# Will this change to a Trainium2 kernel pass its check?

The kernel runs 3 model parts in a row (eva02, sana, gemma270) on the 8 cores of one Trainium2 chip. It is written with Tile and Bass and kept as a source tree under src/, which a build step joins into one file. The check builds it, runs it in the instruction-level simulator with the race detector on, and compares the outputs with a reference. The source before the change passes.

## The change

~~~diff
--- a/src/eva02/attend.py
+++ b/src/eva02/attend.py
@@ -60,6 +60,9 @@
 def run(m, L):
     peaks.whole(m, L, 0, (0, 2))
     peaks.half(m, L, 1, 0, (4, 5))
+    for tile in (2, 3):
+        qkv.project_v(m, L, tile)
+    qkv.keep_v(m, L, 0, m.act)
     qkv.project(m, L, "q", 4, 5, 6, 7)
     qkv.correct(m, L, "q", 1)
     rope.products_beside(m, L, "q", 1, 0)
@@ -70,10 +73,11 @@
         qkv.project_v(m, L, tile)
     peaks.join(m, L, 1)
     peaks.half(m, L, 2, 0, (5, 4))
+    scores(m, L, 1)
     for tile in (6, 7):
         qkv.project_v(m, L, tile)
-    qkv.keep_v(m, L, 1, m.act)
-    L.early_free = [L.v_done]
+    qkv.keep_v(m, L, 1, m.dve)
+    L.early_free = [L.v_done, L.products_at["q", 1][1]]
     m.stream.done("e_qkv", L.v_done)
     L.mixT_at = []
     for tile in range(TILES):
@@ -83,7 +87,7 @@
                 peaks.join(m, L, tile + 1)
             if tile + 2 < TILES:
                 peaks.half(m, L, tile + 2, 0)
-        scores(m, L, s + 1)
+            scores(m, L, s + 1)
         if tile == 1:
             rope.combine(m, L, "q", 1, peaks.next_bank(L), m.act)
         values(m, L, s)
--- a/src/eva02/layer.py
+++ b/src/eva02/layer.py
@@ -36,28 +36,27 @@
     qkv.project(m, L, "k", 3)
     norm_in.token_parts(m, L, 0)
     rope.over_std(m, L, 0, dve)
-    norm_in.stats(m, L, 5, 6)
+    norm_in.stats(m, L, 5, 6, 7)
     norm_in.turn_token_parts(m, L, 0, 6, act)
     norm_in.turn(m, L, 5, act)
     rope.tables(m, L, 0, (6, 7), (act, act))
-    cols.turn(7)
     qkv.project(m, L, "k", 4)
     norm_in.turn(m, L, 6, act)
+    qkv.project(m, L, "k", 5)
+    norm_in.turn(m, L, 7, act)
+    norm_in.join(m, L, 1)
+    norm_in.scale(m, L, "v", pool, strided)
     norm_in.weight_sums(m, L, "qk", strided, 7)
     qkv.project(m, L, "q", 0, 1)
+    cols.turn(6)
     norm_in.weight_parts(m, L, "qk", cols, 7)
-    norm_in.stats(m, L, 7)
-    qkv.project(m, L, "k", 5)
-    norm_in.turn(m, L, 7, act)
+    qkv.project(m, L, "k", 6)
     norm_in.turn_weight_parts(m, L, "qk", 7, act)
-    norm_in.join(m, L, 1)
-    norm_in.scale(m, L, "v", pool, strided)
+    norm_in.token_parts(m, L, 1)
+    rope.over_std(m, L, 1, dve)
     qkv.project(m, L, "q", 2, 3)
-    qkv.project(m, L, "k", 6)
     for n in "kq":
         qkv.correct(m, L, n, 0)
-    norm_in.token_parts(m, L, 1)
-    rope.over_std(m, L, 1, dve)
     qkv.project(m, L, "k", 7)
     norm_in.turn_token_parts(m, L, 1, 6, act)
     norm_in.weight_sums(m, L, "v", strided, 7)
@@ -68,15 +67,12 @@
     norm_in.turn_weight_parts(m, L, "v", 1, act)
     rope.products(m, L, "q", 0, 1)
     rope.combine(m, L, "k", 0, 3, act)
+    rope.products(m, L, "k", 1, 2)
     for tile in (0, 1):
         qkv.project_v(m, L, tile)
-    rope.products(m, L, "k", 1, 2)
     rope.combine(m, L, "q", 0, 5, act)
-    for tile in (2, 3):
-        qkv.project_v(m, L, tile)
     rope.combine(m, L, "k", 1, 4, act)
     m.preload("Exp")
-    qkv.keep_v(m, L, 0, act)
 def rest(m, L, cols, rows, with_half, meanwhile):
     clear_old(m, L)
     marks = project.project(m, L, rows)
--- a/src/schedule.py
+++ b/src/schedule.py
@@ -51,19 +51,18 @@
         hello = m.exchange.hello(E.arm_at["k", 1])
         attend.run(m, E)
         m.preload("Silu")
-        m.stream.issue(upto="e_o2")
-        tokens.load_own(m, E)
-        rows.load(m.sp, ROWS)
-        scols.load(m.sp)
-        gcols.load(m.sp)
+        small = [lambda: rows.load(m.sp, ROWS), lambda: scols.load(m.sp), lambda: gcols.load(m.sp), lambda: tokens.load_own(m, E)]
+        for load, upto in zip(small, ("e_gate0", "e_up0", "e_gate1", "e_up1")):
+            m.stream.issue(upto=upto)
+            load()
         m.stream.issue(upto=m.stream.loads[14].name)
         m.sp.wait(hello)
+        load_cache(m, G, "k", E.early_free)
         project.trade(m, E)
         scols.turn(3)
         gcols.turn(4)
         turn_keys = lambda groups, banks, lane=m.act: [cache.turn_keys(m, G, n, bank, lane) for n, bank in zip(groups, banks)]
-        beside_norm = lambda i: i and turn_keys((0, 1, 2, 3), (2, 3, 7, 2))
-        load_cache(m, G, "k", [E.recv_at, *E.early_free])
+        beside_norm = lambda i: turn_keys(*(((0, 1, 2), (4, 5, 6)), ((3, 4, 5), (2, 3, 7)))[i])
         eva02.rest(m, E, cols, rows, lambda half, mark: norm_in.moments(m, S, half, mark), beside_norm)
         load_cache(m, G, "v", [E.recv_at, E.own_free])
         m.stream.issue(upto="s_up0")
@@ -72,9 +71,9 @@
         there = []
         def beside_norm():
             there.append(m.exchange.to_first("y0", y0_all, E.y, E.y_at))
-            turn_keys((4, 5, 6), (6, 0, 1))
+            turn_keys((6, 7), (6, 0))
         def beside_state():
-            turn_keys((7, 8, 9), (4, 5, 6), m.dve)
+            turn_keys((8, 9), (4, 5), m.dve)
             gemma_tables.build(m, G, gcols)
         sana.to_norm(m, S, scols, rows, beside_norm, beside_state)
         m.stream.issue()
~~~

## Review

This read is to find out how src/schedule.py orders loads, trades, cache turns and waits before the change.

~~~text
$ cat -n src/schedule.py | sed -n '1,80p'
1	from concourse import mybir
2	from src.common import consts, order
3	from src.common.arena import Shelf
4	from src.common.exchange import Exchange
5	from src.common.machine import Machine
6	from src.common.stream import Stream
7	from src.eva02 import attend, layer as eva02, project, tokens
8	from src.eva02.plan import Plan as EvaPlan, loads as eva_loads
9	from src.gemma270 import cache, layer as gemma, tables as gemma_tables
10	from src.gemma270.plan import Plan as GemmaPlan, cols as gemma_cols, load_cache, loads as gemma_loads
11	from src.sana import layer as sana, norm_in
12	from src.sana.plan import Plan as SanaPlan, loads as sana_loads
13	EVA_COLS = [("eva02_g_m", 8), ("eva02_b_m", 8), ("eva02_g_hid", 11), ("eva02_b_hid", 11), ("eva02_b_q", 1), ("eva02_b_k", 1), ("eva02_b_v", 1)]
14	SANA_COLS = [("sana_g_a", 9), ("sana_b_a", 9), ("sana_g_m", 9), ("sana_b_m", 9), ("sana_b_q", 9), ("sana_b_mup", 12)]
15	ROWS = [("eva02_b_gate", 0, 0), ("sana_b_o", 0, 1344), ("eva02_b_up", 32, 0), ("sana_b_mdown", 32, 1344)]
16	ROWS += [("sana_b_k", 64, 0), ("sana_b_v", 64, 1152), ("eva02_b_o", 96, 0), ("eva02_b_down", 96, 1024)]
17	def store(nc, pid, out, sent, own, a=0, b=128):
18	    if a == 0:
19	        nc.sync.dma_start(out=order.blocks(out[:, :])[0], in_=own)
20	    target = out[:, :].rearrange("(p s) d -> p s d", s=8)
21	    source = sent.rearrange("(s p) d -> p s d", s=8)
22	    nc.sync.dma_start(out=target[a:b, 1:8], in_=source[a:b, 1:8], cond=pid == 0)
23	def program(tc, ins, outs):
24	    nc = tc.nc
25	    y0_all = nc.dram_tensor("y0_all", [1024, 1024], outs[0].dtype)[:, :]
26	    y1_all = nc.dram_tensor("y1_all", [1024, 1152], outs[0].dtype)[:, :]
27	    m = Machine(tc, ins)
28	    m.stream, m.exchange = Stream(m), Exchange(m)
29	    m.stream.plan(eva_loads(ins) + sana_loads(ins) + gemma_loads(ins))
30	    E = EvaPlan(m)
31	    S = SanaPlan(m, E.y)
32	    G = GemmaPlan(m, S.y)
33	    shelf = Shelf(m.sbuf, "c", "const")
34	    consts.place(m, shelf)
35	    cols = consts.Columns(m, shelf, "e", EVA_COLS)
36	    scols = consts.Columns(m, shelf, "s", SANA_COLS)
37	    gcols = consts.Columns(m, shelf, "g", gemma_cols())
38	    rows = consts.Rows(m, shelf, 2496)
39	    strided = consts.Strided(m, shelf, "eva02_g_a", "eva02_b_a")
40	    with m.section("eva02"):
41	        consts.load(m, m.act)
42	        tokens.load_all(m, E, lambda: strided.load(m.sp))
43	        consts.build(m)
44	        for x in (cols, scols, gcols):
45	            x.clear()
46	        cols.load(m.sp)
47	        eva02.begin(m, E)
48	        eva02.fill(m, E)
49	        rows.clear()
50	        eva02.projections(m, E, cols, strided)
51	        hello = m.exchange.hello(E.arm_at["k", 1])
52	        attend.run(m, E)
53	        m.preload("Silu")
54	        m.stream.issue(upto="e_o2")
55	        tokens.load_own(m, E)
56	        rows.load(m.sp, ROWS)
57	        scols.load(m.sp)
58	        gcols.load(m.sp)
59	        m.stream.issue(upto=m.stream.loads[14].name)
60	        m.sp.wait(hello)
61	        project.trade(m, E)
62	        scols.turn(3)
63	        gcols.turn(4)
64	        turn_keys = lambda groups, banks, lane=m.act: [cache.turn_keys(m, G, n, bank, lane) for n, bank in zip(groups, banks)]
65	        beside_norm = lambda i: i and turn_keys((0, 1, 2, 3), (2, 3, 7, 2))
66	        load_cache(m, G, "k", [E.recv_at, *E.early_free])
67	        eva02.rest(m, E, cols, rows, lambda half, mark: norm_in.moments(m, S, half, mark), beside_norm)
68	        load_cache(m, G, "v", [E.recv_at, E.own_free])
69	        m.stream.issue(upto="s_up0")
70	    with m.section("sana"):
71	        m.preload("Gelu_apprx_tanh")
72	        there = []
73	        def beside_norm():
74	            there.append(m.exchange.to_first("y0", y0_all, E.y, E.y_at))
75	            turn_keys((4, 5, 6), (6, 0, 1))
76	        def beside_state():
77	            turn_keys((7, 8, 9), (4, 5, 6), m.dve)
78	            gemma_tables.build(m, G, gcols)
79	        sana.to_norm(m, S, scols, rows, beside_norm, beside_state)
80	        m.stream.issue()
~~~

This read is to find out how attend.run hands banks, scores and values to each other in src/eva02/attend.py.

~~~text
$ cat -n src/eva02/attend.py | sed -n '1,80p'
1	from concourse import mybir
2	from src.eva02 import peaks, qkv, rope
3	OP = mybir.AluOpType
4	ACT = mybir.ActivationFunctionType
5	SUMS = 7
6	TILES = 8
7	def scores(m, L, step):
8	    tile, part = divmod(step, 2)
9	    pair = 2 * ((step + 1) % 2)
10	    at = slice(tile * 128, (tile + 1) * 128)
11	    for h in range(2):
12	        m.bank_wait(pair + h)
13	    for j in range(4):
14	        key = (4 * part + j) * 128
15	        for h in range(2):
16	            out = m.psum.bank(pair + h)[:, j * 128 : (j + 1) * 128]
17	            q, k = (L.arm[n][peaks.rows(h), :] for n in "qk")
18	            m.nc.tensor.matmul(out, k[:, key : key + 128], q[:, at], start=j == 0, stop=False, skip_group_check=True)
19	    m.pe.wait(L.row_at[tile])
20	    for h in range(2):
21	        row = L.peaks[peaks.rows(h), at].unsqueeze(1).to_broadcast([64, 4, 128])
22	        inst = m.nc.tensor.matmul(m.psum.bank(pair + h), L.minus[peaks.rows(h), :], row, start=False, stop=True, skip_group_check=True)
23	    m.act.wait(m.pe.mark(inst), L.p_free[step % 3])
24	    src = m.psum.banks(pair, 2).rearrange("p a b -> p (a b)")
25	    mark = m.act.mark(m.nc.scalar.activation(L.p[:, step % 3, :], src, ACT.Exp, bias=m.const["zero"][:, 0:1], scale=0.125))
26	    m.bank_free(mark, pair, pair + 1)
27	    L.p_at[step % 3] = mark
28	def values(m, L, step):
29	    tile, part = divmod(step, 2)
30	    m.pe.wait(L.p_at[step % 3], L.va_at, L.row_at.get(tile + 1) if part else None)
31	    if part == 0:
32	        m.bank_wait(SUMS)
33	    for j in range(4):
34	        for h in range(2):
35	            out = m.psum.bank(SUMS)[:, h * 65 : h * 65 + 65]
36	            at = h * 512 + j * 128
37	            inst = m.nc.tensor.matmul(
38	                out, L.p[:, step % 3, at : at + 128], L.va[:, 4 * part + j, h, 0:65], start=part + j + h == 0, stop=part == 1 and j == 3, skip_group_check=True
39	            )
40	    L.p_free[step % 3] = m.pe.mark(inst)
41	def divide(m, L, tile):
42	    v, dve = m.nc.vector, m.dve
43	    dve.wait(L.p_free[(2 * tile + 1) % 3])
44	    src = m.psum.bank(SUMS, 130).rearrange("p (h e) -> p h e", e=65)
45	    over = L.over[:, tile, :]
46	    dve.wait(dve.mark(v.reciprocal(over, src[:, :, 64])))
47	    out = L.mix[:, tile, :].rearrange("p (h e) -> p h e", h=2)
48	    L.mix_at[tile] = dve.mark(v.tensor_tensor(out, src[:, :, 0:64], over.unsqueeze(2).to_broadcast([128, 2, 64]), OP.mult))
49	    m.bank_free(L.mix_at[tile], SUMS)
50	def turn_mix(m, L, tiles, bank, lane):
51	    m.pe.wait(*(L.mix_at[tile] for tile in tiles))
52	    m.bank_wait(bank)
53	    ps = m.psum.half_words(bank, 128 * len(tiles))
54	    for i, tile in enumerate(tiles):
55	        inst = m.nc.tensor.transpose(ps[:, i * 128 : (i + 1) * 128], L.mix[:, tile, :], m.const["eye"])
56	    lane.wait(m.pe.mark(inst))
57	    copy = m.nc.scalar.copy if lane is m.act else m.nc.vector.tensor_copy
58	    L.mixT_at.append(lane.mark(copy(L.mixT[:, tiles[0] * 128 : tiles[-1] * 128 + 128], ps)))
59	    m.bank_free(L.mixT_at[-1], bank)
60	def run(m, L):
61	    peaks.whole(m, L, 0, (0, 2))
62	    peaks.half(m, L, 1, 0, (4, 5))
63	    qkv.project(m, L, "q", 4, 5, 6, 7)
64	    qkv.correct(m, L, "q", 1)
65	    rope.products_beside(m, L, "q", 1, 0)
66	    peaks.half(m, L, 1, 1, (0, 1))
67	    peaks.move(m, L, 0, 4, True, m.act)
68	    scores(m, L, 0)
69	    for tile in (4, 5):
70	        qkv.project_v(m, L, tile)
71	    peaks.join(m, L, 1)
72	    peaks.half(m, L, 2, 0, (5, 4))
73	    for tile in (6, 7):
74	        qkv.project_v(m, L, tile)
75	    qkv.keep_v(m, L, 1, m.act)
76	    L.early_free = [L.v_done]
77	    m.stream.done("e_qkv", L.v_done)
78	    L.mixT_at = []
79	    for tile in range(TILES):
80	        s = 2 * tile
~~~

The lines showed scores taking banks 2 and 3 or 0 and 1, p slots by step modulo 3, and the order of projections. Possible hazards are v results overwritten before keep_v, scale tiles, early_free, bank order and the stream. This read is to find out where qkv.py places raw v and what keep_v waits for.

~~~text
$ cat -n src/eva02/qkv.py | sed -n '1,40p'
1	from concourse import mybir
2	from src.eva02 import norm_in
3	OP = mybir.AluOpType
4	ACT = mybir.ActivationFunctionType
5	BANKS = {("k", 0): 3, ("k", 1): 4, ("q", 0): 5, ("q", 1): 6}
6	def project(m, L, n, *tiles):
7	    for tile in tiles:
8	        g, i = divmod(tile, 4)
9	        if i == 0:
10	            m.bank_wait(BANKS[n, g])
11	        m.pe.wait(L.xT_at[tile], L.wg_at[n])
12	        out = m.psum.bank(BANKS[n, g])[:, i * 128 : (i + 1) * 128]
13	        for k in range(8):
14	            m.nc.tensor.matmul(out, L.wg[n][:, k, :], L.xT[:, k, tile * 128 : (tile + 1) * 128], start=i + k == 0, stop=False, skip_group_check=True)
15	def correct(m, L, n, g):
16	    m.pe.wait(L.ax_at[g], L.aw_at[n])
17	    at, i = slice(g * 512, (g + 1) * 512), norm_in.NAMES.index(n)
18	    L.raw_at[n, g] = m.pe.mark(m.nc.tensor.matmul(m.psum.bank(BANKS[n, g]), L.aw[:, i, :], L.ax[:, at], start=False, stop=True, skip_group_check=True))
19	def project_v(m, L, tile):
20	    bank, at = 7 - tile // 4, slice(tile * 128, (tile + 1) * 128)
21	    if tile % 4 == 0:
22	        m.bank_wait(bank)
23	    m.pe.wait(L.xT_at[tile], L.wg_at["v"], L.ax_at[tile // 4], L.aw_at["v"])
24	    out = m.psum.bank(bank)[:, (tile % 4) * 128 : (tile % 4 + 1) * 128]
25	    for k in range(8):
26	        m.nc.tensor.matmul(out, L.xT[:, k, at], L.wg["v"][:, k, :], start=k == 0, stop=False)
27	    L.v_done = m.pe.mark(m.nc.tensor.matmul(out, L.ax[:, at], L.aw[:, 2, :], start=False, stop=True))
28	def keep_v(m, L, g, lane):
29	    lane.wait(L.v_done, L.va_ones, L.rstd_at[g])
30	    bank, tiles = 7 - g, range(4 * g, 4 * g + 4)
31	    src = m.psum.bank(bank).rearrange("p (t h e) -> p t h e", t=4, h=2)
32	    if lane is m.act:
33	        for tile in tiles:
34	            out = L.va[:, tile, :, 0:64]
35	            L.va_at = m.act.mark(m.nc.scalar.activation(out, src[:, tile % 4, :, :], ACT.Identity, bias=m.const["zero"][:, 0:1], scale=L.rstd[:, tile : tile + 1]))
36	    else:
37	        over = L.rstd[:, tiles[0] : tiles[-1] + 1].unsqueeze(2).to_broadcast([128, 4, 64])
38	        for h in range(2):
39	            L.va_at = lane.mark(lane.e.tensor_tensor(L.va[:, tiles[0] : tiles[-1] + 1, h, 0:64], src[:, :, h, :], over, OP.mult))
40	    m.bank_free(L.va_at, bank)
~~~

In qkv.py lines 19-40, project_v fills bank 7 or 6 and keep_v waits for v_done and frees the bank; L.va_at is overwritten, so an act then dve split leaves only the dve mark. This read is to find out what norm_in.stats, scale, weight_sums and weight_parts use.

~~~text
$ cat -n src/eva02/norm_in.py | sed -n '1,80p'
1	from concourse import mybir
2	from src.eva02 import config as C
3	OP = mybir.AluOpType
4	ACT = mybir.ActivationFunctionType
5	TURN_BANKS = (0, 1, 2)
6	NAMES = "qkv"
7	def stats(m, L, *tiles):
8	    v, dve = m.nc.vector, m.dve
9	    for t in tiles:
10	        dve.wait(L.x_at[t])
11	        for h in range(2):
12	            L.stats_at = dve.mark(v.bn_stats(L.xstats[:, t, h, :], L.x[:, t, h * 512 : (h + 1) * 512]))
13	def join(m, L, g):
14	    m.dve.wait(L.stats_at)
15	    at = slice(g * 4, g * 4 + 4)
16	    for t in range(g * 4, g * 4 + 4):
17	        L.joined_at[g] = m.dve.mark(m.nc.vector.bn_aggr(L.mv[:, t, :], L.xstats[:, t, :, :].rearrange("p a b -> p (a b)")))
18	    m.act.wait(L.joined_at[g], m.const["ones_at"])
19	    L.std_at[g] = m.act.mark(m.nc.scalar.activation(L.std[:, at], L.mv[:, at, 1], ACT.Sqrt, bias=m.const["eps"], scale=1.0))
20	def token_parts(m, L, g):
21	    v, dve = m.nc.vector, m.dve
22	    at = slice(g * 4, g * 4 + 4)
23	    cx, mean, std = L.cx[:, at, :], L.mv[:, at, 0], L.std[:, at]
24	    dve.wait(L.filled, L.joined_at[g])
25	    a = dve.mark(v.tensor_scalar(cx[:, :, 0:4:2], L.mv[:, at, 0:1].to_broadcast([128, 4, 2]), -1.0, None, OP.mult))
26	    dve.wait(L.std_at[g])
27	    L.rstd_at[g] = dve.mark(v.reciprocal(L.rstd[:, at], std))
28	    b = dve.mark(v.tensor_copy(cx[:, :, 3:7:2], std.unsqueeze(2).to_broadcast([128, 4, 2])))
29	    dve.wait(a)
30	    dve.mark(v.scalar_tensor_tensor(cx[:, :, 1], mean, -1.0, cx[:, :, 0], OP.mult, OP.subtract))
31	    dve.wait(b)
32	    L.cx_at[g] = dve.mark(v.tensor_tensor(cx[:, :, 4], std, cx[:, :, 3], OP.subtract))
33	def copy(m, lane):
34	    return m.nc.scalar.copy if lane is m.act else m.nc.vector.tensor_copy
35	def turn_token_parts(m, L, g, bank, lane):
36	    m.pe.wait(L.cx_at[g], m.const["eye_at"])
37	    m.bank_wait(bank)
38	    out = m.psum.half_words(bank, 512)
39	    for t in range(4):
40	        inst = m.nc.tensor.transpose(out[:, t * 128 : (t + 1) * 128], L.cx[:, g * 4 + t, :], m.const["eye"])
41	    lane.wait(m.pe.mark(inst))
42	    L.ax_at[g] = lane.mark(copy(m, lane)(L.ax[:, g * 512 : (g + 1) * 512], out))
43	    m.bank_free(L.ax_at[g], bank)
44	def scale(m, L, n, lane, strided, ks=range(C.KT)):
45	    lane.wait(L.w_at[n], strided.loaded)
46	    for k in ks:
47	        inst = lane.e.tensor_scalar(L.wg[n][:, k, :], L.w[n][:, k, :], strided.gain(k), None, OP.mult)
48	    L.wg_at.setdefault(n, []).append(lane.mark(inst))
49	def weight_sums(m, L, names, strided, bank):
50	    m.pe.wait(*(L.wg_at[n] for n in names), m.const["ones_at"])
51	    m.bank_wait(bank)
52	    for n in names:
53	        at = 2 * NAMES.index(n)
54	        for j in range(2):
55	            for k in range(C.KT):
56	                lhs, rhs = (L.wg[n], m.const["ones"][:, 0:1]) if j == 0 else (L.w[n], strided.shift(k))
57	                inst = m.nc.tensor.matmul(m.psum.bank(bank)[:, at + j : at + j + 1], lhs[:, k, :], rhs, start=k == 0, stop=k == C.KT - 1)
58	    L.sums_at = m.pe.mark(inst)
59	def weight_parts(m, L, names, cols, bank):
60	    v, dve = m.nc.vector, m.dve
61	    i0, n = NAMES.index(names[0]), len(names)
62	    ps = m.psum.bank(bank, 6).rearrange("p (i j) -> p i j", j=2)[:, i0 : i0 + n, :]
63	    cw, b = L.cw[:, i0 : i0 + n, :], L.bias[:, i0 : i0 + n]
64	    given = cols.at[f"eva02_b_{names[0]}"][0]
65	    dve.wait(L.sums_at, L.filled, cols.ready)
66	    one = dve.mark(v.tensor_copy(cw[:, :, 0:2], ps[:, :, 0:1].to_broadcast([128, n, 2])))
67	    two = dve.mark(v.tensor_tensor(b, ps[:, :, 1], cols.t[:, given : given + n], OP.add))
68	    dve.wait(one)
69	    freed = dve.mark(v.tensor_tensor(cw[:, :, 2], ps[:, :, 0], cw[:, :, 0], OP.subtract))
70	    m.bank_free(freed, bank)
71	    dve.wait(two)
72	    three = dve.mark(v.tensor_copy(cw[:, :, 3:5], b.unsqueeze(2).to_broadcast([128, n, 2])))
73	    dve.wait(three)
74	    L.cw_at = dve.mark(v.tensor_tensor(cw[:, :, 5], b, cw[:, :, 3], OP.subtract))
75	def turn_weight_parts(m, L, names, bank, lane):
76	    i0, n = NAMES.index(names[0]), len(names)
77	    m.pe.wait(L.cw_at, m.const["eye_at"])
78	    m.bank_wait(bank)
79	    out = m.psum.half_words(bank, 128 * n)
80	    for i in range(n):
~~~

In norm_in.py, weight_sums takes the given bank and weight_parts waits for cols.ready at line 65 and frees it; join waits for stats_at. This read is to find out how turn and turn_weight_parts choose banks and what they wait for.

~~~text
$ cat -n src/eva02/norm_in.py | sed -n '80,96p'
80	    for i in range(n):
81	        inst = m.nc.tensor.transpose(out[:, i * 128 : (i + 1) * 128], L.cw[:, i0 + i, :], m.const["eye"])
82	    lane.wait(m.pe.mark(inst))
83	    mark = lane.mark(copy(m, lane)(L.aw[:, i0 : i0 + n, :].rearrange("p i n -> p (i n)"), out))
84	    m.bank_free(mark, bank)
85	    L.aw_at |= {name: mark for name in names}
86	def turn(m, L, t, lane):
87	    bank = TURN_BANKS[t % 3]
88	    m.pe.wait(L.x_at[t], m.const["eye_at"])
89	    m.bank_wait(bank)
90	    out = m.psum.half_words(bank)
91	    for k in range(C.KT):
92	        inst = m.nc.tensor.transpose(out[:, k * 128 : (k + 1) * 128], L.x[:, t, k : C.D : 8], m.const["eye"])
93	    lane.wait(m.pe.mark(inst))
94	    dst = L.xT[:, :, t * 128 : (t + 1) * 128]
95	    L.xT_at[t] = lane.mark(copy(m, lane)(dst, out.rearrange("p (k t) -> p k t", k=C.KT)))
96	    m.bank_free(L.xT_at[t], bank)
~~~

The change moves cols.turn from bank 7 to bank 6. This read is to find out what machine.py does in bank_wait, bank_free, wait and mark.

~~~text
$ cat -n src/common/machine.py | sed -n '1,77p'
1	from contextlib import contextmanager
2	from concourse import mybir
3	from src.common import arena
4	class Lane:
5	    def __init__(self, tc, engine, name):
6	        self.e = engine
7	        self.sem = tc.alloc_semaphore(f"{name}_count")
8	        self.n, self.seen, self.section = 0, {}, None
9	    def enter(self, section):
10	        self.n, self.section = 0, section
11	        self.seen = {k: v for k, v in self.seen.items() if k[1] is None}
12	    def mark(self, inst):
13	        inst.then_inc(self.sem, 1)
14	        self.n += 1
15	        return (self.sem, self.n, self.section)
16	    @property
17	    def so_far(self):
18	        return (self.sem, self.n, self.section)
19	    def wait(self, *marks):
20	        for m in marks:
21	            if isinstance(m, list):
22	                self.wait(*m)
23	            elif m is not None and m[2] in (None, self.section):
24	                sem, value, section = m
25	                key = (id(sem), section)
26	                if self.seen.get(key, 0) < value:
27	                    self.e.wait_ge(sem, value)
28	                    self.seen[key] = value
29	class Batch:
30	    def __init__(self, tc, name):
31	        self.sem = tc.alloc_semaphore(name)
32	        self.n = 0
33	    def add(self, lane, out, in_):
34	        lane.e.dma_start(out=out, in_=in_).then_inc(self.sem, 16)
35	        self.n += 16
36	    @property
37	    def all(self):
38	        return (self.sem, self.n, None)
39	class Machine:
40	    def __init__(self, tc, ins):
41	        nc = tc.nc
42	        self.tc, self.nc, self.ins = tc, nc, ins
43	        self.pe = Lane(tc, nc.tensor, "pe")
44	        self.act = Lane(tc, nc.scalar, "act")
45	        self.dve = Lane(tc, nc.vector, "dve")
46	        self.pool = Lane(tc, nc.gpsimd, "pool")
47	        self.sp = Lane(tc, nc.sync, "sp")
48	        self.lanes = (self.pe, self.act, self.dve, self.pool, self.sp)
49	        self.sbuf = arena.Sbuf(nc)
50	        self.psum = arena.Psum(nc)
51	        self.const = {}
52	        self.stream = None
53	        self.exchange = None
54	    @contextmanager
55	    def section(self, name):
56	        done = {}
57	        for lane in self.lanes:
58	            lane.enter(name)
59	        self.psum.free = [None] * 8
60	        before = {i.name for i in self.nc.all_instructions()}
61	        with self.tc.tile_critical(name=name, done=done):
62	            self.also, self.named = {}, []
63	            yield self
64	            body = [i for i in self.nc.all_instructions() if i.name not in before]
65	            mine = [*self.sbuf.touched(body), self.psum.t[:], *self.named]
66	            for lane in self.lanes[:4]:
67	                if lane.n:
68	                    done[(lane.sem, lane.n)] = mine
69	            for (sem, value, _), tensors in self.also.items():
70	                done[(sem, value)] = tensors
71	    def preload(self, function):
72	        self.nc.scalar.preload_act_table(getattr(mybir.ActivationFunctionType, function))
73	    def bank_wait(self, bank):
74	        self.pe.wait(self.psum.free[bank])
75	    def bank_free(self, mark, *banks):
76	        for b in banks:
77	            self.psum.free[b] = mark
~~~

The change issues the stream in four steps with constant loads between them. This read is to find out how stream.issue, done and the loads order, wait and count in stream.py.

~~~text
$ cat -n src/common/stream.py | sed -n '1,59p'
1	from src.common import arena
2	from src.common.arena import BF16
3	def ktiles(w, a, b, rows=None):
4	    lo, hi = rows or (0, w.shape[0])
5	    return w[lo:hi, a:b].rearrange("(k p) n -> p k n", p=128)
6	class Load:
7	    def __init__(self, name, parts):
8	        self.name, self.parts = name, parts
9	        self.ready = self.freed = self.slot = None
10	        self.after = ()
11	class Stream:
12	    def __init__(self, m):
13	        self.m = m
14	        ring = m.sbuf.place("ring", [128, arena.SLOTS, arena.SLOT_BYTES // 2], BF16, "ring", 0)
15	        self.slots = [ring[:, i, :] for i in range(arena.SLOTS)]
16	        self.sems = [m.tc.alloc_semaphore(f"slot{i}") for i in range(arena.SLOTS)]
17	        self.level = [0] * arena.SLOTS
18	        self.loads, self.issued, self.by_name = [], 0, {}
19	    def plan(self, loads):
20	        for load in loads:
21	            i = len(self.loads)
22	            load.slot = i % arena.SLOTS
23	            self.level[load.slot] += 16 * len(load.parts)
24	            load.ready = (self.sems[load.slot], self.level[load.slot], None)
25	            self.loads.append(load)
26	            self.by_name[load.name] = load
27	    def view(self, load, part):
28	        at, shape, _ = load.parts[part]
29	        n = 1
30	        for d in shape[1:]:
31	            n *= d
32	        flat = self.slots[load.slot][0 : shape[0], at : at + n]
33	        return flat if len(shape) == 2 else flat.rearrange("p (a b) -> p a b", b=shape[2])
34	    def use(self, name, part=0):
35	        load = self.by_name[name]
36	        self.m.pe.wait(load.ready)
37	        return self.view(load, part)
38	    def use_all(self, name, n):
39	        load = self.by_name[name]
40	        self.m.pe.wait(load.ready)
41	        tiles = sum(shape[1] for _, shape, _ in load.parts)
42	        return self.slots[load.slot][:, 0 : tiles * n].rearrange("p (k n) -> p k n", n=n)
43	    def done(self, name, mark):
44	        self.by_name[name].freed = mark
45	    def hold(self, name, *marks):
46	        self.by_name[name].after = marks
47	    def issue(self, upto=None):
48	        lane = self.m.sp
49	        while self.issued < len(self.loads):
50	            i = self.issued
51	            load = self.loads[i]
52	            if i >= arena.SLOTS:
53	                lane.wait(self.loads[i - arena.SLOTS].freed)
54	            lane.wait(*load.after)
55	            for part, (_, _, source) in enumerate(load.parts):
56	                lane.e.dma_start(out=self.view(load, part), in_=source).then_inc(self.sems[load.slot], 16)
57	            self.issued += 1
58	            if load.name == upto:
59	                return
~~~

The change drops E.recv_at from the wait of the key cache load. This read is to find out where plan.py of gemma270 places the cache tiles and what load_cache waits for.

~~~text
$ cat -n src/gemma270/plan.py | sed -n '1,69p'
1	import concourse.bass as bass
2	from src.common.arena import BF16, FP32, Shelf
3	from src.common.machine import Batch
4	from src.common.stream import Load, ktiles
5	from src.gemma270 import config as C
6	class Plan:
7	    def __init__(self, m, y1):
8	        self.y1 = y1
9	        s = m.sbuf
10	        self.k = s.place("g_k", [128, C.SEQS, C.TILES, 2, 128], BF16, "early", 0)
11	        self.v = s.place("g_v", [128, C.SEQS, C.TILES, 2, 128], BF16, "early", 17408)
12	        w = Shelf(s, "g", "work", 33792)
13	        self.one_plus = w.put("one_plus", [128, 20], FP32)
14	        self.gain = w.put("gain", [128, 5, 2], FP32)
15	        self.rot = w.put("rot", [128, 2, 5, 2], FP32)
16	        self.xT = w.put("xT", [128, C.KT, 2], FP32)
17	        self.sq = w.put("sq", [128, 80], FP32)
18	        self.rstd = w.put("rstd", [128, 5], FP32)
19	        self.diag = w.put("diag", [128, 6, 16], FP32)
20	        self.tmp = w.put("tmp", [128, 80], FP32)
21	        self.h = w.put("h", [128, C.KT, 2], BF16)
22	        self.xsq = w.put("xsq", [128, C.KT, 10], FP32)
23	        self.qkv = w.put("qkv", [128, 12, 2], FP32)
24	        self.a = w.put("a", [128, 5, 2, 2], FP32)
25	        self.b = w.put("b", [128, 5, 2, 2], FP32)
26	        self.q16 = w.put("q16", [128, 2, 2, 4], BF16)
27	        self.k16 = w.put("k16", [128, 2, 2], BF16)
28	        self.s = w.put("s", [128, 2, C.TILES + 1, 4], FP32)
29	        self.p = w.put("p", [128, 2, C.TILES + 1, 4], BF16)
30	        self.peak = w.put("peak", [128, 8], BF16)
31	        self.diag16 = w.put("diag16", [128, 8], BF16)
32	        self.top = w.put("top", [128, 8], FP32)
33	        self.sums = w.put("sums", [128, 8], FP32)
34	        self.fresh = w.put("fresh", [128, 2, 2, 4], FP32)
35	        self.mix = w.put("mix", [128, 8, 2], BF16)
36	        self.y = w.put("y", [128, C.KT, 2], FP32)
37	        self.xm = w.put("xm", [128, C.KT, 2], FP32)
38	        self.h2 = w.put("h2", [128, C.KT, C.TOKENS], BF16)
39	        self.gelu = w.put("gelu", [128, 2, C.TOKENS], FP32)
40	        self.hid = w.put("hid", [128, 2, C.TOKENS], BF16)
41	        self.part = w.put("part", [128, C.KT, C.TOKENS], FP32)
42	        self.fin = w.put("fin", [128, C.KT, C.TOKENS], FP32)
43	        self.xs = w.put("xs", [128, C.KT, C.TOKENS], FP32)
44	        self.xrow = w.put("xrow", [128, C.D], FP32)
45	        self.rows = w.put("rows", [128, C.D], BF16)
46	        self.all = m.exchange.box("g_all", [128, 8, C.KT, 2], FP32)
47	        self.parts = m.exchange.box("g_parts", [128, 8, C.KT * C.TOKENS], FP32)
48	def cols():
49	    n = lambda x: "gemma270_" + x
50	    return [(n("g_a"), 5), (n("g_a2"), 5), (n("g_m"), 5), (n("g_m2"), 5), (n("g_qn"), 2), (n("g_kn"), 2), (n("cos"), 1), (n("sin"), 1)]
51	def loads(ins):
52	    w = {k: ins["gemma270_w_" + k] for k in ("q", "k", "v", "o", "gate", "up", "down")}
53	    return [
54	        Load("g_q0", [(0, [128, 5, 640], ktiles(w["q"], 0, 640))]),
55	        Load("g_q1k", [(0, [128, 5, 384], ktiles(w["q"], 640, 1024)), (1920, [128, 5, 256], ktiles(w["k"], 0, 256))]),
56	        Load("g_vg", [(0, [128, 5, 256], ktiles(w["v"], 0, 256)), (1280, [128, 5, 256], ktiles(w["gate"], 0, 256))]),
57	        Load("g_o0", [(0, [128, 5, 640], ktiles(w["o"], 0, 640, (0, 640)))]),
58	        Load("g_o1d", [(0, [128, 3, 640], ktiles(w["o"], 0, 640, (640, 1024))), (1920, [128, 2, 640], ktiles(w["down"], 0, 640))]),
59	        Load("g_up", [(0, [128, 5, 256], ktiles(w["up"], 0, 256))]),
60	    ]
61	def load_cache(m, L, which, after):
62	    m.sp.wait(*after)
63	    L.kv_at = getattr(L, "kv_at", {})
64	    for n, dst in ((which, getattr(L, which)),):
65	        for b in range(C.SEQS):
66	            batch = Batch(m.tc, f"cache_{n}{b}")
67	            src = m.ins[f"gemma270_{n}_past"][bass.ds(m.pid + 8 * b, 1), 0, :, :].squeeze(0)
68	            batch.add(m.sp, dst[:, b, :, :, :].rearrange("p t f e -> p t (f e)"), src.rearrange("(t p) e -> p t e", p=128))
69	            L.kv_at[n, b] = batch.all
~~~

The early_free list now holds v_done and the second q products mark. This read is to find out where the plan of eva02 places its tiles, so that the bytes under the cache can be compared.

~~~text
$ cat -n src/eva02/plan.py | sed -n '1,68p'
1	from src.common.arena import BF16, FP32, Shelf
2	from src.eva02 import config as C
3	from src.common.stream import Load, ktiles
4	class Plan:
5	    def __init__(self, m):
6	        s, place = m.sbuf, m.sbuf.place
7	        self.x = place("e_x", [128, 8, C.D], BF16, "early", 0)
8	        self.xT = place("e_xT", [128, C.KT, C.TOKENS], BF16, "early", 16384)
9	        w = Shelf(s, "e", "work")
10	        self.trigT = w.put("trigT", [128, 2, C.TOKENS], BF16)
11	        self.t = w.put("t", [128, 3, 2, 512], BF16)
12	        wg = w.put("wg", [128, 3, C.KT, 128], BF16)
13	        self.wg = {n: wg[:, i, :, :] for i, n in enumerate("qkv")}
14	        self.ax = w.put("ax", [128, C.TOKENS], BF16)
15	        self.aw = w.put("aw", [128, 3, 128], BF16)
16	        self.cw = w.put("cw", [128, 3, 128], BF16)
17	        self.bias = w.put("bias", [128, 3], FP32)
18	        self.arm = {"q": w.put("qa", [128, C.TOKENS], BF16), "k": w.put("ka", [128, C.TOKENS], BF16)}
19	        self.peaks = w.put("peaks", [128, C.TOKENS], BF16)
20	        self.spread = w.put("spread", [128, 8, 128], BF16)
21	        self.minus = w.put("minus", [128, 128], BF16)
22	        self.va = w.put("va", [128, 8, 2, 66], BF16)
23	        self.p = w.put("p", [128, 3, C.TOKENS], BF16)
24	        self.wide = self.p[:, 0, :].rearrange("p (t i d) -> p t i d", t=8, i=2)
25	        self.cx = self.p[:, 2, :].rearrange("p (t n) -> p t n", t=8)
26	        self.peak = w.put("peak", [128, 8, 2, 2], FP32)
27	        self.over = w.put("over", [128, 8, 2], FP32)
28	        self.mix = w.put("mix", [128, 8, 128], BF16)
29	        self.trig = w.put("trig", [128, 2, 8, 32], BF16)
30	        self.xstats = w.put("xstats", [128, 8, 2, 6], FP32)
31	        self.mv = w.put("mv", [128, 8, 2], FP32)
32	        self.rstd = w.put("rstd", [128, 8], FP32)
33	        self.std = w.put("std", [128, 8], FP32)
34	        assert w.at <= 40576, w.at
35	        self.mixT = place("e_mixT", [128, C.TOKENS], BF16, "work", 40576)
36	        self.own = place("e_own", [128, C.D], BF16, "early", 32768)
37	        self.recv = m.exchange.box("e_recv", [128, 8, 128], BF16)
38	        f = Shelf(s, "f", "work")
39	        self.x1 = f.put("x1", [128, C.D], FP32)
40	        self.z = f.put("z", [128, C.D], BF16)
41	        self.zT = [f.put("zT", [128, C.KT, 128], BF16), m.exchange.box("f_zT_peer", [128, C.KT, 128], BF16)]
42	        self.silu = f.put("silu", [128, 2, C.CHUNK], FP32)
43	        self.hid = f.put("hid", [128, 2, C.HID], FP32)
44	        self.zh = f.put("zh", [128, 2, C.HID], BF16)
45	        self.y = f.put("y", [128, C.D], BF16)
46	        self.zhT = f.put("zhT", [128, 2, C.HID_KT, 128], BF16)
47	        self.part = f.put("part", [128, C.D], BF16)
48	        self.stats = [f.put(f"stats{g}", [128, C.HID_CHUNKS, 6], FP32) for g in range(2)]
49	        self.half = f.put("half", [128, 2, 2], FP32)
50	        self.both = f.put("both", [128, 2, 4], FP32)
51	        self.theirs = f.put("theirs", [128, 2, 2], FP32)
52	        self.hrstd = f.put("hrstd", [128, 2], FP32)
53	        self.half_peer = [m.exchange.box(f"f_half_peer{g}", [128, 2], FP32) for g in range(2)]
54	        self.part_peer = m.exchange.box("f_part_peer", [128, C.D], BF16)
55	        self.ffn_shelf = f
56	def loads(ins):
57	    w = {k: ins["eva02_w_" + k] for k in ("q", "k", "v", "o", "gate", "up", "down")}
58	    out = [Load("e_qkv", [])]
59	    for i, (a, b) in enumerate(((0, 3), (3, 6), (6, 8))):
60	        out.append(Load(f"e_o{i}", [(0, [128, b - a, C.D], ktiles(w["o"][a * 128 : b * 128, :], 0, C.D))]))
61	    for c in range(C.HID_CHUNKS):
62	        for n in ("gate", "up"):
63	            out.append(Load(f"e_{n}{c}", [(0, [128, C.KT, C.CHUNK], ktiles(w[n], c * C.CHUNK, (c + 1) * C.CHUNK))]))
64	    for i in range(3):
65	        out.append(Load(f"e_down{i}", [(0, [128, 3, C.D], ktiles(w["down"][i * 384 : (i + 1) * 384, :], 0, C.D))]))
66	    tail = [(0, [128, 1, C.D], ktiles(w["down"][1152:1280, :], 0, C.D)), (C.D, [128, 1, C.D], ktiles(w["down"][C.HID - 128 :, :], 0, C.D))]
67	    out.append(Load("e_down3", tail))
68	    return out
~~~

The two plans place g_k at early 0 under e_x at 0 and e_xT at 16384, g_v at 17408 and e_own at 32768; machine.py and stream.py showed waits by count and one sp queue. This read is to find out what products_at holds and which tiles and banks rope uses.

~~~text
$ cat -n src/eva02/rope.py | sed -n '1,51p'
1	from concourse import mybir
2	from src.eva02.qkv import BANKS
3	OP = mybir.AluOpType
4	def over_std(m, L, g, lane):
5	    at = slice(g * 4, g * 4 + 4)
6	    lane.wait(L.trig_at, L.rstd_at[g])
7	    over = L.rstd[:, at].unsqueeze(2).unsqueeze(3).to_broadcast([128, 4, 32, 2])
8	    for i in range(2):
9	        dst = L.wide[:, at, i, :].rearrange("p t (d r) -> p t d r", r=2)
10	        L.wide_at[g] = lane.mark(lane.e.tensor_tensor(dst, L.trig[:, i, at, :].unsqueeze(3).to_broadcast([128, 4, 32, 2]), over, OP.mult))
11	def tables(m, L, g, banks, lanes):
12	    m.pe.wait(L.wide_at[g], m.const["eye_at"])
13	    L.tables_at[g] = []
14	    for i, (bank, lane) in enumerate(zip(banks, lanes)):
15	        copy = m.nc.scalar.copy if lane is m.act else m.nc.vector.tensor_copy
16	        m.bank_wait(bank)
17	        for t in range(4):
18	            for h in range(2):
19	                out = m.psum.bank(bank)[64 * h : 64 * h + 64, t * 128 : (t + 1) * 128]
20	                inst = m.nc.tensor.matmul(out, L.wide[:, 4 * g + t, i, :], m.const["eye"], start=True, stop=True)
21	        lane.wait(m.pe.mark(inst))
22	        L.tables_at[g].append(lane.mark(copy(L.trigT[:, i, g * 512 : (g + 1) * 512], m.psum.bank(bank))))
23	        m.bank_free(L.tables_at[g][-1], bank)
24	def products(m, L, n, g, slot):
25	    v, dve = m.nc.vector, m.dve
26	    dve.wait(L.raw_at[n, g], L.tables_at[g], L.turn_free.get(slot))
27	    x = m.psum.bank(BANKS[n, g]).unsqueeze(1).to_broadcast([128, 2, 512])
28	    done = dve.mark(v.tensor_tensor(L.t[:, slot, :, :], x, L.trigT[:, :, g * 512 : (g + 1) * 512], OP.mult))
29	    L.products_at[n, g] = (slot, done)
30	    m.bank_free(done, BANKS[n, g])
31	def products_beside(m, L, n, g, slot):
32	    at, g_ = slice(g * 512, (g + 1) * 512), m.nc.gpsimd
33	    m.act.wait(L.raw_at[n, g])
34	    x = L.x[:, 0, 0:512]
35	    copied = m.act.mark(m.nc.scalar.copy(x, m.psum.bank(BANKS[n, g])))
36	    m.bank_free(copied, BANKS[n, g])
37	    m.pool.wait(copied, L.tables_at[g], L.turn_free.get(slot))
38	    for i in range(2):
39	        done = m.pool.mark(g_.tensor_tensor(L.t[:, slot, i, :], x, L.trigT[:, i, at], OP.mult))
40	    L.products_at[n, g] = (slot, done)
41	def combine(m, L, n, g, bank, lane):
42	    at, t = slice(g * 512, (g + 1) * 512), m.nc.tensor
43	    slot, done = L.products_at[n, g]
44	    m.pe.wait(done, m.const["eye_at"])
45	    m.bank_wait(bank)
46	    t.matmul(m.psum.bank(bank), m.const["eye"], L.t[:, slot, 0, :], start=True, stop=False)
47	    summed = L.turn_free[slot] = m.pe.mark(t.matmul(m.psum.bank(bank), m.const["swap"], L.t[:, slot, 1, :], start=False, stop=True))
48	    lane.wait(summed)
49	    copy = m.nc.scalar.copy if lane is m.act else m.nc.vector.tensor_copy
50	    L.arm_at[n, g] = lane.mark(copy(L.arm[n][:, at], m.psum.bank(bank)))
51	    m.bank_free(L.arm_at[n, g], bank)
~~~

products_beside in rope.py lines 31-40 parks a copy in L.x, read by pool, so its mark in early_free matters. The plan places e_own at early 32768 and an exchange box e_recv. This read is to find out on which queue and after which marks tokens.py loads x, the weights and own.

~~~text
$ cat -n src/eva02/tokens.py | sed -n '1,35p'
1	import concourse.bass as bass
2	from src.common import order
3	from src.common.machine import Batch
4	def load_all(m, L, gains):
5	    x = order.blocks(m.ins["eva02_x"][:, :])
6	    L.x_at, L.w_at = [], {}
7	    m.stream.issue(upto="e_qkv")
8	    slot = m.stream.slots[m.stream.by_name["e_qkv"].slot]
9	    L.w = {n: slot[:, i * 1024 : (i + 1) * 1024].rearrange("p (k n) -> p k n", k=8) for i, n in enumerate("qkv")}
10	    def load(name, out, in_):
11	        b = Batch(m.tc, name)
12	        b.add(m.sp, out, in_)
13	        return b.all
14	    def weights(n):
15	        L.w_at[n] = load(f"w_{n}", L.w[n], m.ins[f"eva02_w_{n}"].rearrange("(p k) n -> p k n", k=8))
16	    for s in range(8):
17	        L.x_at.append(load(f"x_{s}", L.x[:, s, :], x[s]))
18	        if s == 0:
19	            gains()
20	        if s == 1:
21	            weights("k")
22	        if s == 3:
23	            weights("q")
24	            load_trig(m, L, m.sp)
25	    weights("v")
26	def load_own(m, L):
27	    m.pid = m.nc.sync.partition_id()
28	    b = Batch(m.tc, "own")
29	    b.add(m.sp, L.own, order.blocks(m.ins["eva02_x"][:, :])[bass.ds(m.pid, 1)].squeeze(0))
30	    L.own_at = b.all
31	def load_trig(m, L, lane):
32	    b = Batch(m.tc, "trig")
33	    for i, name in enumerate(("eva02_cos", "eva02_sin")):
34	        b.add(lane, L.trig[:, i, :, :].rearrange("p j d -> p (j d)"), m.ins[name][:, :].rearrange("(p j) d -> p (j d)", j=8))
35	    L.trig_at = b.all
~~~

The plan files place tiles in regions named early and work, and stream.py places its slots in the region ring. This read is to find out region bounds, the ring slot count and the Psum helper in arena.py.

~~~text
$ cat -n src/common/arena.py | sed -n '1,57p'
1	from concourse import mybir
2	FP32, BF16 = mybir.dt.float32, mybir.dt.bfloat16
3	WIDTH = {FP32: 4, BF16: 2}
4	BASE, END = 16512, 228320
5	SLOT_BYTES, SLOTS = 7168, 15
6	REGIONS = {
7	    "const": 10624,
8	    "ring": SLOT_BYTES * SLOTS,
9	    "early": 34816,
10	    "mail": 15680,
11	}
12	REGIONS["work"] = END - BASE - sum(REGIONS.values())
13	def region_start(name):
14	    at = BASE
15	    for key, size in REGIONS.items():
16	        if key == name:
17	            return at
18	        at += size
19	    raise KeyError(name)
20	class Sbuf:
21	    def __init__(self, nc):
22	        self.nc = nc
23	        self.placed = {}
24	        nc.alloc_sbuf_tensor("slab", [128, END - BASE], mybir.dt.uint8)
25	        assert nc.sbuf_base == END, nc.sbuf_base
26	    def place(self, name, shape, dtype, region, offset):
27	        n = WIDTH[dtype]
28	        for d in shape[1:]:
29	            n *= d
30	        assert offset % 32 == 0 and offset + n <= REGIONS[region], f"{name}: {offset}+{n} > {REGIONS[region]}"
31	        at = region_start(region) + offset
32	        self.placed[name] = self.nc.alloc_sbuf_tensor_at(name, list(shape), dtype, offset=at)[:]
33	        return self.placed[name]
34	    def touched(self, instructions):
35	        aps = [getattr(a, "bass_ap", None) for i in instructions for a in (*i.ins, *i.outs)]
36	        names = {a.tensor.name for a in aps if a is not None}
37	        return [t for t in self.placed.values() if t.tensor.name in names]
38	class Shelf:
39	    def __init__(self, sbuf, prefix, region, offset=0):
40	        self.sbuf, self.prefix, self.region, self.at = sbuf, prefix, region, offset
41	    def put(self, name, shape, dtype):
42	        n = WIDTH[dtype]
43	        for d in shape[1:]:
44	            n *= d
45	        t = self.sbuf.place(f"{self.prefix}_{name}", shape, dtype, self.region, self.at)
46	        self.at += -(-n // 32) * 32
47	        return t
48	class Psum:
49	    def __init__(self, nc):
50	        self.t = nc.alloc_psum_tensor("banks", [128, 8, 512], FP32)
51	        self.free = [None] * 8
52	    def bank(self, b, cols=512):
53	        return self.t[:, b, 0:cols]
54	    def banks(self, b, n):
55	        return self.t[:, b : b + n, :]
56	    def half_words(self, b, cols=1024):
57	        return self.t[:, b, :].bitcast(BF16)[:, 0:cols]
~~~

arena.py gives 15 slots. Shelf tiles of sana/plan.py were not opened. Does the changed kernel pass the check?

## Verdict

1. The change reorders projections, moves keep_v(0) and scores(1), puts keep_v(1) on dve, loads g_k without recv_at, and regroups key turns.
2. Early bytes: g_k covers 0 to 17408, over e_x and the start of e_xT. recv_at covered the old readers. Now v_done follows PE's turns and projections, and through ax_at the bn_stats; products_at["q",1][1] covers the act copy and pool reads of L.x (rope.py 34-40). e_own starts at 32768. Closed.
3. va: keep_v(1) leaves a dve mark only. values waits for p_at, an act count later than keep_v(0), and bank 7 is freed by that keep_v. Closed.
4. Banks: cols.turn(6) avoids bank 7, held from weight_sums to weight_parts. scores(1) waits for banks 0 and 1 at attend.py 12. Closed.
5. p slot 1 aliases neither wide (slot 0) nor cx (slot 2). Closed.
6. Queues: sp waits for v_done and the pool products, which need no later sp load. The four issue steps name loads ahead of loads[14] and below the 15 slots. m.pid is set in load_own before load_cache. No cycle found.
7. Sana turns are banks 6, 0, 4, 5. sana/mix.py and sana/norm_in.py were not opened; that stays open at low weight. The heaviest risk, step 2, comes out safe.

Forecast: passes.

## The check

~~~text
tile_stack_eva02_sana_gemma270.py: 43 modules, 1976 lines
Relative error of output 0 in the simulator: 4.548e-03
Relative error of output 1 in the simulator: 4.139e-03
Relative error of output 2 in the simulator: 5.463e-03
1 passed
~~~

## What the pass rests on

The check printed a pass with three relative errors below 6e-03, so the changed kernel passes the check. The wait on the second q products mark is the piece the safety is judged to rest on, since E.recv_at was dropped from load_cache. Does the kernel fail when the mark alone leaves early_free?

In src/eva02/attend.py the list L.early_free holds L.products_at["q", 1][1], the pool mark of rope.products_beside. It makes sp wait before load_cache writes g_k at early 0 over the copy parked in L.x[:, 0, 0:512], which pool reads at rope.py line 39. The wait for E.recv_at in load_cache covered this before. v_done reaches the act copy through bank 6 but not the pool reads. Without the mark the cache DMA of sequence 0 and the pool reads are unordered, and the race detector should likely report a data race.

~~~diff
--- a/src/eva02/attend.py
+++ b/src/eva02/attend.py
@@ -77,7 +77,7 @@
     for tile in (6, 7):
         qkv.project_v(m, L, tile)
     qkv.keep_v(m, L, 1, m.dve)
-    L.early_free = [L.v_done, L.products_at["q", 1][1]]
+    L.early_free = [L.v_done]
     m.stream.done("e_qkv", L.v_done)
     L.mixT_at = []
     for tile in range(TILES):
~~~

A data race is likely: RaceCondition between the sp DMA that writes g_k from load_cache and the gpsimd tensor_tensor in rope.products_beside that reads e_x. The build itself should likely go through.

~~~text
tile_stack_eva02_sana_gemma270.py: 43 modules, 1976 lines
E   concourse.bass_interp.WorkerRaceCondition: Worker process crashed during simulation: 7 (exit code 1)
E   Worker 7 raised bass_rust.RaceCondition: Single-core race (core 6)
E   WRITE(timed_kernel/g_k_159) without proper synchronization with prior op READ(timed_kernel/e_x_95) which is Pool instruction #39, but this WRITE is only synchronized with Pool instructions through #37. The current op is SDMA packets on HWDGE queue of SP (qSPDynamicHW) engines 0,1,2,3,4,5,6,7,8,9,10,11,12,13,14,15 (#63 on engine 0).
E   Prior Instruction I-821 :  PL TensorTensor out=[dt.bfloat16@timed_kernel/e_t_98_set+512:[[3072, 128], [1, 512]]] in=[dt.bfloat16@timed_kernel/e_x_95_set:[[8192, 128], [1, 512]], dt.bfloat16@timed_kernel/e_trigT_97_set+1536:[[2048, 128], [1, 512]]] op=AluOpType.mult  update:S[pool_count]++1 layer=timed_kernel
E   Current Instruction I-1427 :  SP DMACopy out=[dt.bfloat16@timed_kernel/g_k_159_set:[[8704, 128], [256, 17], [1, 256]], R64[SP_bcreg0_lo:SP_bcreg0_hi]] in=[dt.bfloat16@gemma270_k_past_set:R[SP_tmp_5866][[1024, 32], [32768, 17], [1, 1024]], R64[SP_bcreg0_lo:SP_bcreg0_hi]] queue=qSPDynamicHW mode=Copy oob_is_err=True cce_op=AluOpType.bypass single_packet=False dst_dge_shape=(262144, 4, 512, 17, 1048576, 32, 0, 1) ant_dge_precooked=False  update:S[cache_k0]+=16 layer=timed_kernel
E   Prior READ AP: PhysicalAccessPattern(ap=[[8192, 128], [1, 512]], offset=0, dtype=dt.bfloat16, dynamic_ap_info=None, memref='timed_kernel/e_x_95', memsetref='timed_kernel/e_x_95_set', shape_register=None, bass_ap=None)
E   Current WRITE AP: PhysicalAccessPattern(ap=[[34816, 32], [256, 17], [8704, 4], [1, 256]], offset=0, dtype=dt.bfloat16, dynamic_ap_info=None, memref='timed_kernel/g_k_159', memsetref='timed_kernel/g_k_159_set', shape_register=None, bass_ap=None)
E   Shadow view of prior READ:24
E   Shadow view of current WRITE:825
E   Prior Instruction Traceback:
E     File "test_sim_stack_eva02_sana_gemma270.py", line 1161, in test_tile_stack_eva02_sana_gemma270
E       _rtest()
E     File "test_sim_stack_eva02_sana_gemma270.py", line 867, in test_tile_stack_eva02_sana_gemma270
E       _ret = tile_stack_eva02_sana_gemma270_kernel(tc, ins, outs)
E     File "src/main.py:12, in tile_stack_eva02_sana_gemma270_kernel
E       schedule__program(tc, ins, outs)
E     File "src/schedule.py:52, in schedule__program
E       eva02_attend__run(m, E)
E     File "src/eva02/attend.py:68, in eva02_attend__run
E       eva02_rope__products_beside(m, L, "q", 1, 0)
E     File "src/eva02/rope.py:39, in eva02_rope__products_beside
E       done = m.pool.mark(g_.tensor_tensor(L.t[:, slot, i, :], x, L.trigT[:, i, at], eva02_rope__OP.mult))
E   Current Instruction Traceback:
E     File "test_sim_stack_eva02_sana_gemma270.py", line 1161, in test_tile_stack_eva02_sana_gemma270
E       _rtest()
E     File "test_sim_stack_eva02_sana_gemma270.py", line 867, in test_tile_stack_eva02_sana_gemma270
E       _ret = tile_stack_eva02_sana_gemma270_kernel(tc, ins, outs)
E     File "src/main.py:12, in tile_stack_eva02_sana_gemma270_kernel
E       schedule__program(tc, ins, outs)
E     File "src/schedule.py:60, in schedule__program
E       gemma270_plan__load_cache(m, G, "k", E.early_free)
E     File "src/gemma270/plan.py:68, in gemma270_plan__load_cache
E       batch.add(m.sp, dst[:, b, :, :, :].rearrange("p t f e -> p t (f e)"), src.rearrange("(t p) e -> p t e", p=128))
E     File "src/common/machine.py:34, in add
E       lane.e.dma_start(out=out, in_=in_).then_inc(self.sem, 16)
E   caused by RuntimeError: in instruction I-1427: OpDebugInfo(OpDebugInfoData { op_name: None, tensorizer_id: None, filename: Some("tile_stack_eva02_sana_gemma270.py"), lineno: Some(169), bass_funcname: Some("common_machine__Batch.add"), kernel_name: Some("test_tile_stack_eva02_sana_gemma270:timed_kernel"), 
1 failed
~~~

## Why

In src/schedule.py, load_cache for "k" now stands before project.trade and no longer waits for E.recv_at before its DMA on the sp queue writes g_k at early 0, where e_x also lies. In src/eva02/rope.py, products_beside parks a copy in L.x[:, 0, 0:512], which pool reads. The changed kernel puts L.products_at["q", 1][1], a pool_count mark, in L.early_free, and it passed. With that mark alone removed, the check reported a RaceCondition between Pool instruction #39 reading e_x and the g_k write, synchronized with Pool only through #37. The runs do not isolate the moved projections, the bank choices or keep_v on dve. In these versions, the g_k load held when sp waited for v_done and also for E.recv_at or the products mark, and raced when it waited for v_done without either.

Read before the verdict: src/schedule.py:1-80, src/eva02/attend.py:1-80, src/eva02/qkv.py:1-40, src/eva02/norm_in.py:1-80, src/eva02/norm_in.py:80-96, src/common/machine.py:1-77, src/common/stream.py:1-59, src/gemma270/plan.py:1-69, src/eva02/plan.py:1-68, src/eva02/rope.py:1-51, src/eva02/tokens.py:1-35, src/common/arena.py:1-57.
